# Will this change to a Trainium2 kernel pass its check?

The kernel runs 3 model parts in a row (qwen306, citri, f5) on the 8 cores of one Trainium2 chip. It is written with Tile and Bass and kept as a source tree under src/, which a build step joins into one file. The check builds it, runs it in the instruction-level simulator with the race detector on, and compares the outputs with a reference. The source before the change passes.

## The change

~~~diff
--- a/src/citri/gate.py
+++ b/src/citri/gate.py
@@ -18,8 +18,9 @@
     n = COLS[b]
     with Section(k, f"citri_gate{b}") as s:
         y = [biased(k, s, b, half) for half in range(2)]
-        s.sp.need(y[0])
-        k.stream.pump(s, fill)
+        if fill:
+            s.sp.need(y[0])
+            k.stream.pump(s, fill)
         half = s.dve(nc.vector.tensor_scalar(out=t["lsh"][:, b, :], in0=c.span(f"ls{b}"), scalar1=0.5, scalar2=None, op0=ALU.mult))
         if b == 0:
             y = [blank_outside(k, s, y[i], 3 * i) for i in range(2)]
--- a/src/citri/mix.py
+++ b/src/citri/mix.py
@@ -11,8 +11,7 @@
     for i in range(10 * part, 10 * part + 10):
         m = s.dve(k.nc.vector.tensor_scalar(out=k.t[f"dg{b}"][:, i, :], in0=k.consts.ident[:], scalar1=k.consts.col(f"taps{b}", i), scalar2=None, op0=ALU.mult))
     s.ends_at(m, k.t[f"dg{b}"], k.consts.cols[1], k.consts.ident)
-def mix(k, b, x):
-    block(k, b)
+def sums(k, x):
     x.all_gather((k.t["parts"][:], k.t["part"][:], "R p f -> S p R f"))
 def y_of(k, b, i, n):
     at = (COLS[b] + 1) * (i // 3)
--- a/src/citri/output.py
+++ b/src/citri/output.py
@@ -3,13 +3,16 @@
 from src.citri.config import CT
 from src.common.mm import turn_blocks
 from src.common.order import Section
+from src.qwen306.config import PIECES
 ACT = mybir.ActivationFunctionType
 def own_rows(k):
-    nc, t, c, ar, y0 = k.nc, k.t, k.consts, k.arena, k.q["y0all"]
+    nc, t, c, ar = k.nc, k.t, k.consts, k.arena
     with Section(k, "own_rows") as s:
         turned = s.pe(turn_blocks(s, ar.bank16(6), [t["y1T"][:, i, :] for i in range(CT)]))
-        m = s.act(nc.scalar.copy(y0[:, 0], k.q["y0n"][:]))
-        s.ends_at(m, y0, k.q["y0n"])
+        for i, (c0, c1) in enumerate(PIECES):
+            m = s.act(nc.scalar.copy(k.q[f"y0all{i}"][:, 0], k.q["y0n"][:, c0:c1]))
+            s.ends_at(m, k.q[f"y0all{i}"])
+        s.ends_at(m, k.q["y0n"])
         s.act.need(turned)
         m = s.act(nc.scalar.copy(t["y1all"][0:88, 0], ar.bank16(6)[0:88, 0:768]))
         nc.scalar.preload_act_table(ACT.Exp)
--- a/src/citri/plan.py
+++ b/src/citri/plan.py
@@ -30,7 +30,7 @@
     "diag": (21440, [P, 92], F32),
     "y1T": (21824, [P, 6, 88], BF16),
 }
-IN_RING = {"y1all": (54528, [P, 8, 768], BF16)}
+IN_RING = {"y1all": (33024, [P, 8, 768], BF16)}
 ELSEWHERE = {"cup12": WORK + 36864, "cdown10": WORK + 43008}
 def loads(ins):
     def cut(k):
--- a/src/common/exchange.py
+++ b/src/common/exchange.py
@@ -38,11 +38,13 @@
     def to_zero(self, *moves, sem=0):
         for arm, rank, route in self.arms():
             if not rank:
-                self.cc.wait_entry_barrier(synchronizes=[out[:, 1:] for out, _ in moves])
-            for got, (out, src) in zip(self.cc.sems[sem:], moves):
+                self.cc.wait_entry_barrier(synchronizes=[out[:, 1:] for move in moves for out, _ in move])
+            for got, move in zip(self.cc.sems[sem:], moves):
                 if rank:
-                    self.cc.remote_dma(out[:, rank], src, remote_sem=got, **route(0))
+                    for out, src in move:
+                        self.cc.remote_dma(out[:, rank], src, remote_sem=got, **route(0))
                 else:
                     peers = [logical_to_physical_core_id(arm.logical + r, arm.node_id_4) for r in range(1, 8)]
-                    self.cc.wait_inc(got, sum(route(0, frm=p)["dma_engine_mask"].bit_count() for p in peers), acquire=[out[:, 1:]])
+                    inc = sum(route(0, frm=p)["dma_engine_mask"].bit_count() for p in peers)
+                    self.cc.wait_inc(got, inc * len(move), acquire=[out[:, 1:] for out, _ in move])
 
--- a/src/qwen306/config.py
+++ b/src/qwen306/config.py
@@ -8,4 +8,5 @@
 SCALE = 0.088388348
 A_TILES, B_TILES = (3, 4, 5, 6), (7, 0, 1, 2)
 WARM = 6
+PIECES = (0, 384), (384, 768), (768, 1024)
 
--- a/src/qwen306/output.py
+++ b/src/qwen306/output.py
@@ -1,8 +1,13 @@
 from src.common import kit
+from src.qwen306.config import B_TILES, PIECES
+def rows(k, lo, hi):
+    return [(k.q[f"y0all{i}"][lo:hi], k.q["y0n"][lo:hi, c0:c1]) for i, (c0, c1) in enumerate(PIECES)]
 def store(k):
-    nc, y, out = k.nc, k.q["y0all"], k.outs[0]
+    nc, out = k.nc, k.outs[0]
     with k.tc.If(k.rank(kit.SP) == 0):
-        nc.sync.dma_start(out=out[384:896, :].rearrange("(r t) d -> t r d", t=64), in_=y[0:64])
-        for j, tile in enumerate((7, 0, 1, 2)):
-            nc.sync.dma_start(out=out[128 * tile : 128 * tile + 128, :].rearrange("(r t) d -> t r d", t=16), in_=y[64 + 16 * j : 80 + 16 * j])
+        for i, (c0, c1) in enumerate(PIECES):
+            y = k.q[f"y0all{i}"]
+            nc.sync.dma_start(out=out[384:896, c0:c1].rearrange("(r t) d -> t r d", t=64), in_=y[0:64])
+            for j, tile in enumerate(B_TILES):
+                nc.sync.dma_start(out=out[128 * tile : 128 * tile + 128, c0:c1].rearrange("(r t) d -> t r d", t=16), in_=y[64 + 16 * j : 80 + 16 * j])
 
--- a/src/qwen306/plan.py
+++ b/src/qwen306/plan.py
@@ -1,5 +1,5 @@
 from src.common.arena import BF16, F32, P
-from src.qwen306.config import GROUPS
+from src.qwen306.config import GROUPS, PIECES
 QKV = (("q", 0, 256), ("k", 256, 128), ("v", 384, 128))
 TABLE = {
     **{f"xin{i}": (2048 * i, [P, 1024], BF16) for i in range(8)},
@@ -40,7 +40,7 @@
     "y0T": (31232, [P, 8, 128], BF16),
     "y0n": (33280, [P, 1024], BF16),
 }
-IN_RING = {"y0all": (33024, [P, 8, 1024], BF16)}
+IN_RING = {f"y0all{i}": (at, [P, 8, c1 - c0], BF16) for i, (at, (c0, c1)) in enumerate(zip((54784, 60928, 122368), PIECES))}
 def loads(ins):
     def cut(k):
         return lambda t: t[:].rearrange("p (k n) -> p k n", k=k)
--- a/src/schedule.py
+++ b/src/schedule.py
@@ -2,7 +2,7 @@
 from src.citri import halo
 from src.citri import plan as cplan
 from src.citri.gate import gate
-from src.citri.mix import mix
+from src.citri.mix import block, sums
 from src.common.arena import KEEP
 from src.common.exchange import exchange
 from src.common.kit import ACT, DVE, SP
@@ -53,33 +53,36 @@
 def citri(k):
     t, f = k.t, k.f
     with exchange(k, t["parts"][:]) as x:
-        mix(k, 0, x)
-    gate(k, 0, "fup2", lambda s: setup.condition(k, s))
+        block(k, 0)
+        sums(k, x)
+    gate(k, 0, "fup3", lambda s: setup.condition(k, s))
     mod = (f["mod"][:].rearrange("p (r f) -> p r f", r=8), f["modS"][:], "R p f -> S p R f")
     entry = [(f[f"hA{i}"][:].rearrange("p r k t -> p r (k t)"), f[f"hS{i}"][:].rearrange("p k t -> p (k t)"), "R p f -> S p R f") for i in range(2)]
     entry.append((f["rsA"][:], f["rsS"][:], "R p f -> S p R f"))
-    with exchange(k, t["parts"][:], *(out for out, _, _ in (mod, *entry)), sems=5) as x:
+    y0 = [qwen_output.rows(k, lo, lo + 64) for lo in (0, 64)]
+    with exchange(k, t["parts"][:], *(out for out, _, _ in (mod, *entry)), *(out[:, 1:] for half in y0 for out, _ in half), sems=7) as x:
         x.all_gather(mod, sem=1)
-        mix(k, 1, x)
-        gate(k, 1, "fdown0", lambda s: setup.prepare(k, s), lambda s, i, ready: setup.mean(k, s, i, ready))
+        block(k, 1)
+        x.to_zero(y0[0], sem=5)
+        sums(k, x)
+        x.to_zero(y0[1], sem=6)
+        gate(k, 1, None, lambda s: setup.prepare(k, s), lambda s, i, ready: setup.mean(k, s, i, ready))
         f5_attention.centre(k)
         x.gather_each(*entry[:2], sem=2)
         f5_attention.norm(k)
         x.gather_each(entry[2], sem=4, wait=True)
         citri_output.own_rows(k)
 def f5(k):
-    f = k.f
-    y1, y0a, y0b = ((y, y[:, 0]) for y in (k.t["y1all"][0:88], k.q["y0all"][0:64], k.q["y0all"][64:128]))
-    with exchange(k, f["mA"][:], y1[0][:, 1:], y0a[0][:, 1:], sems=3) as x:
-        x.to_zero(y1, y0a, sem=1)
+    f, y1 = k.f, k.t["y1all"][0:88]
+    with exchange(k, f["mA"][:], y1[:, 1:], sems=2) as x:
+        x.to_zero([(y1, y1[:, 0])], sem=1)
         f5_attention.attention(k)
         x.all_to_all([(f["mA"][:], f["mS"][:])], "R p S t -> S p R t")
     parts = [(f[f"y2all{i}"][:], f[f"y2all{i}"][:, 0]) for i in range(PARTS)]
-    with exchange(k, y0b[0][:, 1:], *(out[:, 1:] for out, _ in parts), stream="out", sems=1 + PARTS) as x:
-        x.to_zero(y0b)
+    with exchange(k, *(out[:, 1:] for out, _ in parts), stream="out", sems=PARTS) as x:
         f5_mlp.mlp(k)
         citri_output.store(k)
         qwen_output.store(k)
-        x.to_zero(*parts, sem=1)
+        x.to_zero(*([part] for part in parts))
     f5_output.store(k)
 
~~~

## Review

The change moves the gathers of y0all from the f5 section into the citri section and alters both fill arguments of gate. Starting from the hunk in src/schedule.py: in what order do the sections run, and which pump fills surround the citri gates?

~~~text
$ cat -n src/schedule.py | sed -n '1,80p'
1	from src.citri import output as citri_output
2	from src.citri import halo
3	from src.citri import plan as cplan
4	from src.citri.gate import gate
5	from src.citri.mix import mix
6	from src.common.arena import KEEP
7	from src.common.exchange import exchange
8	from src.common.kit import ACT, DVE, SP
9	from src.f5 import attention as f5_attention
10	from src.f5 import mlp as f5_mlp
11	from src.f5 import output as f5_output
12	from src.f5 import plan as fplan
13	from src.f5 import setup
14	from src.f5.config import PARTS
15	from src.qwen306 import mlp as qmlp
16	from src.qwen306 import output as qwen_output
17	from src.qwen306 import plan as qplan
18	from src.qwen306.attention import Woven
19	from src.qwen306.oproj import own_x
20	from src.qwen306.start import start, vectors
21	def plans(k):
22	    plan = k.arena.plan
23	    k.q = plan(qplan.TABLE, "q") | plan(qplan.IN_RING, "q", 0)
24	    k.t = plan(cplan.TABLE, "c") | plan(cplan.IN_RING, "c", 0)
25	    k.f = plan(fplan.TABLE, "f") | plan(fplan.KEPT, "f", KEEP)
26	    k.stream.plan(qplan.loads(k.ins))
27	    k.stream.plan(cplan.loads(k.ins), cplan.ELSEWHERE)
28	    k.stream.plan(fplan.loads(k.ins))
29	def run(k):
30	    plans(k)
31	    qwen(k)
32	    citri(k)
33	    f5(k)
34	def qwen(k):
35	    q = k.q
36	    start(k)
37	    own_x(k)
38	    k.stream.fill("down2")
39	    vectors(k)
40	    k.stream.fill("cup00")
41	    woven = Woven(k)
42	    for half, stage in (("B", woven.first), ("A", woven.rest)):
43	        with exchange(k, q[f"mixR{half}"][:]) as x:
44	            stage()
45	            x.all_to_all([tuple(q[f"mix{side}{half}"][:].rearrange("p r h t -> p r (h t)") for side in "RS")], "R p S f -> S p R f")
46	    for engines in ((DVE,), (SP, ACT)):
47	        k.rank(*engines)
48	    qmlp.own_pass(k)
49	    with exchange(k, q["partR0"][:], q["partR1"][:], k.t["eA"][:], sems=3) as x:
50	        qmlp.partner_pass(k, x)
51	        qmlp.finish(k, "fwo0")
52	        halo.gather(k, x, 2)
53	def citri(k):
54	    t, f = k.t, k.f
55	    with exchange(k, t["parts"][:]) as x:
56	        mix(k, 0, x)
57	    gate(k, 0, "fup2", lambda s: setup.condition(k, s))
58	    mod = (f["mod"][:].rearrange("p (r f) -> p r f", r=8), f["modS"][:], "R p f -> S p R f")
59	    entry = [(f[f"hA{i}"][:].rearrange("p r k t -> p r (k t)"), f[f"hS{i}"][:].rearrange("p k t -> p (k t)"), "R p f -> S p R f") for i in range(2)]
60	    entry.append((f["rsA"][:], f["rsS"][:], "R p f -> S p R f"))
61	    with exchange(k, t["parts"][:], *(out for out, _, _ in (mod, *entry)), sems=5) as x:
62	        x.all_gather(mod, sem=1)
63	        mix(k, 1, x)
64	        gate(k, 1, "fdown0", lambda s: setup.prepare(k, s), lambda s, i, ready: setup.mean(k, s, i, ready))
65	        f5_attention.centre(k)
66	        x.gather_each(*entry[:2], sem=2)
67	        f5_attention.norm(k)
68	        x.gather_each(entry[2], sem=4, wait=True)
69	        citri_output.own_rows(k)
70	def f5(k):
71	    f = k.f
72	    y1, y0a, y0b = ((y, y[:, 0]) for y in (k.t["y1all"][0:88], k.q["y0all"][0:64], k.q["y0all"][64:128]))
73	    with exchange(k, f["mA"][:], y1[0][:, 1:], y0a[0][:, 1:], sems=3) as x:
74	        x.to_zero(y1, y0a, sem=1)
75	        f5_attention.attention(k)
76	        x.all_to_all([(f["mA"][:], f["mS"][:])], "R p S t -> S p R t")
77	    parts = [(f[f"y2all{i}"][:], f[f"y2all{i}"][:, 0]) for i in range(PARTS)]
78	    with exchange(k, y0b[0][:, 1:], *(out[:, 1:] for out, _ in parts), stream="out", sems=1 + PARTS) as x:
79	        x.to_zero(y0b)
80	        f5_mlp.mlp(k)
~~~

The printed lines gave the section order and the old fills: fup2 at line 57 and fdown0 at line 64; placement came only as plan calls (lines 21-28), without the offsets of the tables. Starting from k.stream.pump in the diff of gate: how does the stream choose the addresses of loads, and what does pump wait for?

~~~text
$ cat -n src/common/stream.py | sed -n '1,80p'
1	from src.common.arena import BF16, P, RING
2	from src.common.order import Section
3	SEMS = 12
4	class Item:
5	    def __init__(self, name, cols, parts):
6	        self.name, self.cols, self.parts = name, cols, parts
7	        self.at = self.t = self.sem = self.mark = self.section = self.freed = None
8	class Stream:
9	    def __init__(self, kit):
10	        self.kit = kit
11	        self.sems = [kit.tc.alloc_semaphore(f"ring{i}") for i in range(SEMS)]
12	        self.items, self.order, self.issued, self.head = {}, [], 0, 0
13	    def plan(self, loads, elsewhere={}):
14	        for name, cols, parts in loads:
15	            self.items[name] = item = Item(name, cols, parts)
16	            item.at, item.sem = elsewhere.get(name), self.sems[len(self.order) % SEMS]
17	            if item.at is None:
18	                item.at = self.head if self.head + 2 * cols <= RING else 0
19	                self.head = item.at + (2 * cols + 31) // 32 * 32
20	            item.t = self.kit.arena.at(f"w_{name}", [P, cols], BF16, item.at)
21	            self.order.append(item)
22	    def overwritten(self, item):
23	        end = item.at + 2 * item.cols
24	        return [o for o in self.order[: self.order.index(item)] if o.at < end and item.at < o.at + 2 * o.cols]
25	    def fill(self, last):
26	        with Section(self.kit, f"stream_{last}") as s:
27	            self.pump(s, last)
28	    def pump(self, s, last, engine=None):
29	        while self.issued < len(self.order):
30	            item = self.order[self.issued]
31	            self.issued += 1
32	            for before in self.overwritten(item):
33	                assert before.freed, f"{item.name} would overwrite {before.name}, still in use"
34	                if before.freed[0] is s:
35	                    s.sp.need(before.freed[1])
36	            for view, src in item.parts:
37	                item.mark = s.dma(item.sem, view(item.t), src, engine)
38	            item.section = s
39	            s.ends_at(item.mark, item.t)
40	            if item.name == last:
41	                return item
42	    def use(self, s, name):
43	        item = self.items[name]
44	        assert item.section is not None, f"{name} is not loaded yet"
45	        return item, (item.mark if item.section is s else None)
46	    def free(self, s, name, mark):
47	        self.items[name].freed = (s, mark)
48	        s.ends_at(mark, self.items[name].t)
~~~

Stream.plan places each load not named in elsewhere at head, wraps at RING, and aligns to 32 bytes; pump asserts only against earlier stream items, not against y0all0-2 or y1all. To place these on real bytes, starting from the names RING, KEEP and WORK: where are pump, fill and free points of the stream?

~~~text
$ grep -rnE 'RING\b|KEEP\b|WORK\b|\.pump\(|\.fill\(|\.free\(|\.use\(|IN_RING|y0all|y1all|y0n|finish\(' src
src/citri/mix.py:53:        items = [k.stream.use(s, f"cup{b}{g}") for g in range(3)]
src/citri/mix.py:103:        downs = [k.stream.use(s, f"cdown{b}{j}") for j in range(3)]
src/citri/mix.py:121:            k.stream.free(s, f"cup{b}{j}", up[j])
src/citri/mix.py:122:            k.stream.free(s, f"cdown{b}{j}", done)
src/citri/output.py:8:    nc, t, c, ar, y0 = k.nc, k.t, k.consts, k.arena, k.q["y0all"]
src/citri/output.py:11:        m = s.act(nc.scalar.copy(y0[:, 0], k.q["y0n"][:]))
src/citri/output.py:12:        s.ends_at(m, y0, k.q["y0n"])
src/citri/output.py:14:        m = s.act(nc.scalar.copy(t["y1all"][0:88, 0], ar.bank16(6)[0:88, 0:768]))
src/citri/output.py:16:        s.ends_at(m, t["y1all"], ar.psum[3])
src/citri/output.py:22:            nc.sync.dma_start(out=out[first : first + 8 * n, :].rearrange("(r t) d -> t r d", t=n), in_=t["y1all"][slot : slot + n])
src/citri/gate.py:22:        k.stream.pump(s, fill)
src/citri/gate.py:31:        w, _ = k.stream.use(s, f"cse{b}")
src/citri/gate.py:59:        k.stream.free(s, f"cse{b}", last)
src/citri/plan.py:2:from src.common.arena import BF16, F32, P, WORK
src/citri/plan.py:33:IN_RING = {"y1all": (54528, [P, 8, 768], BF16)}
src/citri/plan.py:34:ELSEWHERE = {"cup12": WORK + 36864, "cdown10": WORK + 43008}
src/schedule.py:6:from src.common.arena import KEEP
src/schedule.py:23:    k.q = plan(qplan.TABLE, "q") | plan(qplan.IN_RING, "q", 0)
src/schedule.py:24:    k.t = plan(cplan.TABLE, "c") | plan(cplan.IN_RING, "c", 0)
src/schedule.py:25:    k.f = plan(fplan.TABLE, "f") | plan(fplan.KEPT, "f", KEEP)
src/schedule.py:38:    k.stream.fill("down2")
src/schedule.py:40:    k.stream.fill("cup00")
src/schedule.py:51:        qmlp.finish(k, "fwo0")
src/schedule.py:72:    y1, y0a, y0b = ((y, y[:, 0]) for y in (k.t["y1all"][0:88], k.q["y0all"][0:64], k.q["y0all"][64:128]))
src/qwen306/output.py:3:    nc, y, out = k.nc, k.q["y0all"], k.outs[0]
src/qwen306/start.py:11:        k.stream.pump(s, "wq")
src/qwen306/start.py:12:        k.stream.pump(s, "wv", nc.scalar)
src/qwen306/start.py:26:    k.stream.fill("wo3")
src/qwen306/mlp.py:21:            item, loaded = k.stream.use(s, f"{w}{j}")
src/qwen306/mlp.py:30:                k.stream.free(s, f"{w}{j}", done[-1])
src/qwen306/mlp.py:52:    item = [k.stream.use(s, f"down{j}") for j in range(GROUPS)]
src/qwen306/mlp.py:65:            k.stream.pump(s, "cdown10")
src/qwen306/mlp.py:82:        k.stream.pump(s, "cse1")
src/qwen306/mlp.py:94:def finish(k, fill):
src/qwen306/mlp.py:112:        k.stream.pump(s, fill)
src/qwen306/mlp.py:114:            k.stream.free(s, f"down{j}", last)
src/qwen306/mlp.py:120:        out = s.act(nc.scalar.copy(q["y0n"][:], ar.bank16(0)))
src/qwen306/mlp.py:125:        s.ends_at(out, q["y0n"], ar.psum[0])
src/qwen306/plan.py:41:    "y0n": (33280, [P, 1024], BF16),
src/qwen306/plan.py:43:IN_RING = {"y0all": (33024, [P, 8, 1024], BF16)}
(76 lines in all)
~~~

The grep gave the citri uses and frees and showed that finish pumps at src/qwen306/mlp.py:112, and cut off 36 of 76 lines, so the values of RING, KEEP and WORK stay open. Starting from IN_RING in both plan files and the arena import: how are regions laid out, and what ordering does the arena register between overlapping tiles?

~~~text
$ cat -n src/common/arena.py | sed -n '1,80p'
1	from concourse import mybir
2	BF16, F32 = mybir.dt.bfloat16, mybir.dt.float32
3	P = 128
4	RING = 126 * 1024
5	KEEP = RING
6	WORK = KEEP + 8192
7	TOTAL = 207 * 1024
8	class Arena:
9	    def __init__(self, nc, stack):
10	        self.nc = nc
11	        self.base = (nc.sbuf_base + 31) // 32 * 32
12	        stack.enter_context(nc.sbuf_tensor("arena", [P, TOTAL], mybir.dt.uint8))
13	        self.placed = {}
14	        self.warm = self.at("warm", [P, 512], BF16, KEEP + 4480)
15	        self.psum = [nc.alloc_psum_tensor(f"pair{i}", [P, 1024], F32) for i in range(4)]
16	    def at(self, name, shape, dtype, offset):
17	        size = 4 if dtype == F32 else 2
18	        for n in shape[1:]:
19	            size *= n
20	        assert offset + size <= TOTAL, (name, offset, size)
21	        t = self.nc.alloc_sbuf_tensor_at(name, list(shape), dtype, offset=self.base + offset)
22	        self.placed[name] = t
23	        return t
24	    def plan(self, table, prefix, base=WORK):
25	        return {n: self.at(f"{prefix}_{n}", shape, dtype, base + off) for n, (off, shape, dtype) in table.items()}
26	    def bank(self, i):
27	        return self.psum[i // 2][:, (i % 2) * 512 : (i % 2 + 1) * 512]
28	    def bank16(self, i):
29	        return self.bank(i).bitcast(BF16)
~~~

Starting from the TABLE entries y0n and y1T and the IN_RING hunk, read together with the arena: which f5 tiles, kept tiles and f5 weight loads exist in the third plan that the new offsets 54784, 60928, 122368 and 33024 may meet?

~~~text
$ cat -n src/f5/plan.py | sed -n '1,80p'
1	from src.common.arena import BF16, F32, P
2	from src.f5.config import PARTS, WIDE
3	KEPT = {
4	    "turn": (5504, [P, P], BF16),
5	    "cosT": (6144, [P, 512], BF16),
6	    "sinT": (7168, [P, 512], BF16),
7	}
8	TABLE = {
9	    "cnat": (74240, [P, 2, 4, 32], BF16),
10	    "c32": (66048, [32, 2, 512], BF16),
11	    "spread": (68096, [32, P], BF16),
12	    "th": (58880, [P, 8], F32),
13	    "sc16": (58912, [P, 8], BF16),
14	    "modS": (58944, [P, 6], F32),
15	    "mod": (58976, [P, 48], F32),
16	    "mod1": (59168, [P, 16], F32),
17	    "mb": (59232, [P, 16], F32),
18	    "bias": (59296, [P, 3], F32),
19	    "rs": (59328, [P, 1], F32),
20	    "sh16": (59360, [P, 8], BF16),
21	    "wt": (59392, [P, 384], F32),
22	    "xb": (0, [P, 8, 64], F32),
23	    "cen": (2048, [P, 8, 64], F32),
24	    "nrm": (4096, [P, 8, 64], F32),
25	    "sq": (6144, [P, 8, 64], BF16),
26	    **{f"hS{i}": (7168 + 384 * i, [P, 3, 64], BF16) for i in range(2)},
27	    "rsS": (7936, [P, 64], F32),
28	    "rsA": (2048, [P, 8, 64], F32),
29	    **{f"hA{i}": (22880 + 3072 * i, [P, 8, 3, 64], BF16) for i in range(2)},
30	    "qn": (36864, [P, 3, 512], F32),
31	    "qb": (16384, [P, 3, 512], BF16),
32	    "t1": (59392, [P, 2, 512], BF16),
33	    "t2": (61440, [P, 2, 512], BF16),
34	    "qkT": (63488, [P, 2, 512], BF16),
35	    "V": (65536, [P, 4, 128], BF16),
36	    "dg": (70912, [P, 64], F32),
37	    **{f"prob{i}": (20480 + 2048 * i, [P, 2, 512], BF16) for i in range(2)},
38	    "probT": (24576, [P, 2, 1024], BF16),
39	    "stat": (28672, [P, 32], F32),
40	    "mS": (28800, [P, 8, 64], BF16),
41	    "mA": (29824, [P, 8, 64], BF16),
42	    "x2": (30848, [P, 8, 64], F32),
43	    "h2": (66816, [P, 8, 64], BF16),
44	    "hid": (67840, [P, 16, 64], BF16),
45	    "y2T": (69888, [P, 8, 64], BF16),
46	    "x16": (71168, [P, 8, 64], BF16),
47	    **{f"y2all{i}": (36864 + 4096 * i, [64, 8, WIDE], BF16) for i in range(PARTS)},
48	}
49	def loads(ins):
50	    def cut(k, a=0, b=None):
51	        return lambda t: t[:].rearrange("p (k n) -> p k n", k=k)[:, :, a:b]
52	    def rows(w):
53	        return w.rearrange("(k p) n -> p k n", p=P)
54	    out = [(f"fmod{j}", 3072, [(cut(4), rows(ins["f5_w_mod"][512 * j : 512 * (j + 1), :]))]) for j in range(2)]
55	    out.append(("fqkv", 3072, [(cut(8, 128 * j, 128 * (j + 1)), rows(ins[f"f5_w_{n}"])) for j, n in enumerate("qkv")]))
56	    out += [(f"fwo{j}", 4096, [(cut(4), rows(ins["f5_w_o"][512 * j : 512 * (j + 1), :]))]) for j in range(2)]
57	    out += [(f"fup{j}", 4096, [(cut(8), rows(ins["f5_w_up"][:, 512 * j : 512 * (j + 1)]))]) for j in range(4)]
58	    out += [(f"fdown{j}", 4096, [(cut(4), rows(ins["f5_w_down"][512 * j : 512 * (j + 1), :]))]) for j in range(4)]
59	    return out
~~~

The arena places tiles at base plus offset with no overlap check (arena.py:16-23), RING is 129024 bytes, and f5 loads follow fmod0, fmod1, fqkv, fwo, fup, fdown (f5/plan.py:54-58). To fix head before these loads, starting from the hunk in the qwen306 plan: what are the column counts of its loads, and where does y0n lie?

~~~text
$ cat -n src/qwen306/plan.py | sed -n '30,75p'
30	    "x2T": (0, [P, 8, 128], F32),
31	    "sqT": (16384, [P, 8, 128], BF16),
32	    "h2T": (18432, [P, 8, 128], BF16),
33	    "hidO": (20480, [P, 12, 128], BF16),
34	    "hidP": (23552, [P, 12, 128], BF16),
35	    "h2P": (8576, [P, 8, 128], BF16),
36	    "h2S": (14720, [P, 8, 128], BF16),
37	    **{f"part{side}{i}": (at + 3072 * i, [P, (6, 2)[i], 128], F32) for side, at in (("S", 10624), ("R", 70144)) for i in range(2)},
38	    "sil": (26624, [P, 2, 512], F32),
39	    "rb": (30720, [P, 128], F32),
40	    "y0T": (31232, [P, 8, 128], BF16),
41	    "y0n": (33280, [P, 1024], BF16),
42	}
43	IN_RING = {"y0all": (33024, [P, 8, 1024], BF16)}
44	def loads(ins):
45	    def cut(k):
46	        return lambda t: t[:].rearrange("p (k n) -> p k n", k=k)
47	    def rows(w):
48	        return w.rearrange("(k p) n -> p k n", p=P)
49	    out = [(f"w{w}", 8 * n, [(cut(8), ins[f"qwen306_w_{w}"].rearrange("(p k) n -> p k n", k=8))]) for w, _, n in QKV]
50	    for j in range(4):
51	        out.append((f"wo{j}", 4096, [(cut(4), rows(ins["qwen306_w_o"][512 * j : 512 * (j + 1), :]))]))
52	    for j in range(GROUPS):
53	        for w in ("gate", "up"):
54	            out.append((f"{w}{j}", 4096, [(cut(8), rows(ins[f"qwen306_w_{w}"][:, 512 * j : 512 * (j + 1)]))]))
55	    for j in range(GROUPS):
56	        out.append((f"down{j}", 4096, [(cut(4), rows(ins["qwen306_w_down"][512 * j : 512 * (j + 1), :]))]))
57	    return out
~~~

For the second plan, starting from the y1all and ELSEWHERE lines of the diff: what are the column counts of the citri loads, so that head can be carried from the qwen306 loads to the f5 loads, and which citri work tiles lie over y0n at 33280?

~~~text
$ cat -n src/citri/plan.py | sed -n '1,65p'
1	from src.citri.config import EDGE
2	from src.common.arena import BF16, F32, P, WORK
3	TABLE = {
4	    "dg0": (53760, [P, 30, 128], BF16),
5	    "dg1": (61440, [P, 30, 128], BF16),
6	    "xc0": (4096, [P, 6, 96], BF16),
7	    **{f"xc1{i}": (5248 + 192 * i, [P, 96], BF16) for i in range(6)},
8	    "eS": (6400, [P, 2, EDGE], BF16),
9	    "eA": (49152, [P, 12, 2, EDGE], BF16),
10	    "pre0": (8576, [P, 4, 92], F32),
11	    "cen": (10784, [P, 6, 92], F32),
12	    "sq": (35328, [P, 6, 128], BF16),
13	    "pre1": (14112, [P, 4, 92], F32),
14	    "bias": (15616, [P, 12], F32),
15	    "mean": (15680, [P, 92], F32),
16	    "rstd": (10048, [P, 92], F32),
17	    "h": (70080, [P, 6, 94], BF16),
18	    "hid": (71264, [P, 12, 94], BF16),
19	    "yb": (16384, [P, 6, 92], F32),
20	    "x1": (18592, [P, 6, 92], F32),
21	    "sums": (20800, [P, 3, 12], F32),
22	    "part": (20992, [P, 6], F32),
23	    "parts": (21024, [P, 8, 6], F32),
24	    "pool": (21216, [P, 6], F32),
25	    "pool16": (21248, [P, 6], BF16),
26	    "z16": (21280, [P, 1], BF16),
27	    "gate": (21312, [P, 6], F32),
28	    "lsh": (21344, [P, 2, 6], F32),
29	    "rs": (21408, [P, 1], F32),
30	    "diag": (21440, [P, 92], F32),
31	    "y1T": (21824, [P, 6, 88], BF16),
32	}
33	IN_RING = {"y1all": (54528, [P, 8, 768], BF16)}
34	ELSEWHERE = {"cup12": WORK + 36864, "cdown10": WORK + 43008}
35	def loads(ins):
36	    def cut(k):
37	        return lambda t: t[:, 0:3072].rearrange("p (k n) -> p k n", k=k)
38	    def rows(w):
39	        return w.rearrange("(k p) n -> p k n", p=P)
40	    out = []
41	    for b in (0, 1):
42	        for j in range(3):
43	            out.append((f"cup{b}{j}", 3072, [(cut(6), rows(ins[f"citri_w_up{b}"][:, 512 * j : 512 * (j + 1)]))]))
44	        for j in range(3):
45	            out.append((f"cdown{b}{j}", 3072, [(cut(4), rows(ins[f"citri_w_down{b}"][512 * j : 512 * (j + 1), :]))]))
46	        out.append((f"cse{b}", 1344, [
47	            (lambda t: t[:, 0:576].rearrange("p (k n) -> p k n", k=6), rows(ins[f"citri_w_sq{b}"])),
48	            (lambda t: t[0:96, 576:1344], ins[f"citri_w_ex{b}"][:, :]),
49	        ]))
50	    return out
~~~

Citri loads are 3072 or 1344 columns (citri/plan.py:41-49); citri sq starts at 35328, where y0n ends (33280 plus 2048). Hazards so far: new y0all and y1all bytes over stream loads still in use, remote writes not ordered with readers, and y0 semaphore counts. From the to_zero hunk: what does exchange synchronize, and when does it wait?

~~~text
$ cat -n src/common/exchange.py | sed -n '1,70p'
1	from contextlib import contextmanager
2	from concourse import mybir
3	from concourse.replica_groups import CoreAddress, get_dma_mask_from_physical, logical_to_physical_core_id
4	ALL = [list(range(8))]
5	@contextmanager
6	def exchange(k, *outs, stream=None, sems=1):
7	    with k.tc.collective(replica_groups=ALL, shared_outs=list(outs), sems=sems, stream=stream, alternate_barrier_sems=True) as cc:
8	        yield Group(k, cc)
9	class Group:
10	    def __init__(self, k, cc):
11	        self.k, self.cc = k, cc
12	    def all_to_all(self, pairs, pattern, sem=0):
13	        inc = sum(self.cc.remote_dma_broadcast_einops(out, src, remote_sem=self.cc.sems[sem], rearrange=pattern) for out, src in pairs)
14	        self.cc.wait_inc(self.cc.sems[sem], inc, acquire=[out for out, _ in pairs])
15	    def all_gather(self, *moves, sem=0):
16	        inc = sum(self.cc.remote_dma_broadcast_einops(out, src, remote_sem=self.cc.sems[sem], repeat=pattern) for out, src, pattern in moves)
17	        self.cc.wait_inc(self.cc.sems[sem], inc, acquire=[out for out, _, _ in moves])
18	    def gather_each(self, *moves, sem=0, wait=False):
19	        for got, (out, src, pattern) in zip(self.cc.sems[sem:], moves):
20	            inc = self.cc.remote_dma_broadcast_einops(out, src, remote_sem=got, repeat=pattern)
21	            self.cc.wait_inc(got, inc, acquire=[out], block_collective=wait and out is moves[-1][0])
22	    def arms(self):
23	        for arm in self.k.tc.SwitchCoreId([mybir.EngineType.Pool]):
24	            rank, me = arm.logical % 8, arm.pa.phys
25	            def route(to, frm=me, arm=arm, rank=rank):
26	                phys = logical_to_physical_core_id(arm.logical - rank + to, arm.node_id_4)
27	                at = CoreAddress.from_physical(phys)
28	                return dict(pid=at.pnc, routing_id=at.rid, dma_engine_mask=get_dma_mask_from_physical(frm, phys))
29	            yield arm, rank, route
30	    def to_partner(self, *moves):
31	        for _, rank, route in self.arms():
32	            way = route(rank ^ 1)
33	            for sem, (out, src) in zip(self.cc.sems, moves):
34	                self.cc.remote_dma(out, src, remote_sem=sem, **way)
35	            got = way["dma_engine_mask"].bit_count()
36	        for sem, (out, _) in zip(self.cc.sems, moves):
37	            self.cc.wait_inc(sem, got, acquire=[out])
38	    def to_zero(self, *moves, sem=0):
39	        for arm, rank, route in self.arms():
40	            if not rank:
41	                self.cc.wait_entry_barrier(synchronizes=[out[:, 1:] for out, _ in moves])
42	            for got, (out, src) in zip(self.cc.sems[sem:], moves):
43	                if rank:
44	                    self.cc.remote_dma(out[:, rank], src, remote_sem=got, **route(0))
45	                else:
46	                    peers = [logical_to_physical_core_id(arm.logical + r, arm.node_id_4) for r in range(1, 8)]
47	                    self.cc.wait_inc(got, sum(route(0, frm=p)["dma_engine_mask"].bit_count() for p in peers), acquire=[out[:, 1:]])
~~~

Head at the f5 loads also depends on GROUPS (qwen306/plan.py:52-56), and the earlier grep was cut off before f5. Starting from the names fqkv, fmod and the removed fill fdown0: what is GROUPS, and which f5 code uses and frees these loads?

~~~text
$ grep -rnE 'GROUPS =|WIDE.*=|fqkv|fmod|fwo|fup|fdown|stream\.(pump|fill|use|free)|def (condition|prepare|mean|centre|norm|attention|mlp)\b' src
src/citri/mix.py:53:        items = [k.stream.use(s, f"cup{b}{g}") for g in range(3)]
src/citri/mix.py:103:        downs = [k.stream.use(s, f"cdown{b}{j}") for j in range(3)]
src/citri/mix.py:121:            k.stream.free(s, f"cup{b}{j}", up[j])
src/citri/mix.py:122:            k.stream.free(s, f"cdown{b}{j}", done)
src/citri/config.py:4:WIDE = 96
src/citri/gate.py:22:        k.stream.pump(s, fill)
src/citri/gate.py:31:        w, _ = k.stream.use(s, f"cse{b}")
src/citri/gate.py:59:        k.stream.free(s, f"cse{b}", last)
src/schedule.py:38:    k.stream.fill("down2")
src/schedule.py:40:    k.stream.fill("cup00")
src/schedule.py:51:        qmlp.finish(k, "fwo0")
src/schedule.py:57:    gate(k, 0, "fup2", lambda s: setup.condition(k, s))
src/schedule.py:64:        gate(k, 1, "fdown0", lambda s: setup.prepare(k, s), lambda s, i, ready: setup.mean(k, s, i, ready))
src/qwen306/config.py:6:GROUPS = HID // 512
src/qwen306/start.py:11:        k.stream.pump(s, "wq")
src/qwen306/start.py:12:        k.stream.pump(s, "wv", nc.scalar)
src/qwen306/start.py:26:    k.stream.fill("wo3")
src/qwen306/mlp.py:21:            item, loaded = k.stream.use(s, f"{w}{j}")
src/qwen306/mlp.py:30:                k.stream.free(s, f"{w}{j}", done[-1])
src/qwen306/mlp.py:52:    item = [k.stream.use(s, f"down{j}") for j in range(GROUPS)]
src/qwen306/mlp.py:65:            k.stream.pump(s, "cdown10")
src/qwen306/mlp.py:82:        k.stream.pump(s, "cse1")
src/qwen306/mlp.py:112:        k.stream.pump(s, fill)
src/qwen306/mlp.py:114:            k.stream.free(s, f"down{j}", last)
src/qwen306/qkv.py:13:        self.w, self.scaled = {n: k.stream.use(s, f"w{n}")[0].t for n, _, _ in QKV}, {}
src/qwen306/qkv.py:133:            self.k.stream.free(s, f"w{name}", self.pe_q[7])
src/qwen306/oproj.py:23:    need = [k.stream.use(s, f"wo{j}") for j in range(4)]
src/qwen306/oproj.py:45:        k.stream.free(s, f"wo{j}", heads)
src/f5/config.py:7:PARTS, WIDE = 4, 256
src/f5/output.py:7:            (nc.sync, nc.scalar)[part % 2].dma_start(out=out[:, WIDE * part : WIDE * part + WIDE].rearrange("(r t) d -> t r d", t=64), in_=f[f"y2all{part}"][:])
src/f5/mlp.py:8:def mlp(k):
src/f5/mlp.py:13:        wo = [k.stream.use(s, f"fwo{j}") for j in range(2)]
src/f5/mlp.py:30:            k.stream.free(s, f"fwo{j}", last)
src/f5/mlp.py:40:                item, loaded = k.stream.use(s, f"fup{2 * g + i // 4}")
src/f5/mlp.py:48:        downs = [k.stream.use(s, f"fdown{j}") for j in range(4)]
src/f5/mlp.py:71:            k.stream.free(s, f"fup{j}", up)
src/f5/mlp.py:72:            k.stream.free(s, f"fdown{j}", last)
src/f5/setup.py:40:    w = [k.stream.use(s, f"fmod{j}") for j in range(2)]
src/f5/setup.py:46:        k.stream.free(s, f"fmod{j}", last)
src/f5/setup.py:49:def condition(k, s):
(55 lines in all)
~~~

Fills and frees came through f5/setup.py:46 before the list was cut; GROUPS is HID // 512, and in to_zero rank 0 waits for the entry barrier with the given tiles (exchange.py:40-41). fmod0 and fmod1 lie where y0all0 and y0all1 go, so, following setup.py:40 and the condition and prepare calls in the diff: when are they last read, and when is fqkv read?

~~~text
$ cat -n src/f5/setup.py | sed -n '30,95p'
30	    m = s.act(nc.scalar.activation(f["th"][:], cond, ACT.Tanh, scale=0.5))
31	    s.dve.need(m)
32	    m = s.dve(nc.vector.scalar_tensor_tensor(out=f["th"][:], in0=f["th"][:], scalar=1.0, in1=cond, op0=ALU.add, op1=ALU.mult))
33	    s.dve.need(m)
34	    m = s.dve(nc.vector.tensor_scalar(out=f["sc16"][:], in0=f["th"][:], scalar1=0.5, scalar2=None, op0=ALU.mult))
35	    s.ends_at(m, f["th"], f["sc16"], k.consts.cols[2])
36	    return m
37	def modulate(k, s, bank, ready):
38	    f = k.f
39	    s.pe.need(ready)
40	    w = [k.stream.use(s, f"fmod{j}") for j in range(2)]
41	    s.pe.need(*[loaded for _, loaded in w])
42	    for i in range(6):
43	        m = chain(s, k.arena.bank(bank)[:, i : i + 1], [(cols(blocks(w[kk // 4][0].t, 4)[:, kk % 4, :], i), f["sc16"][:, kk : kk + 1]) for kk in range(KT)])
44	    last = s.pe(m)
45	    for j in range(2):
46	        k.stream.free(s, f"fmod{j}", last)
47	    s.ends_at(last, f["sc16"])
48	    return last
49	def condition(k, s):
50	    done = modulate(k, s, 5, silu_cond(k, s))
51	    def keep():
52	        s.dve.need(done)
53	        m = s.dve(k.nc.vector.tensor_tensor(out=k.f["modS"][:], in0=k.arena.bank(5)[:, 0:6], in1=k.consts.span("f5_b_mod"), op=ALU.add))
54	        s.ends_at(m, k.f["modS"], k.consts.cols[2], k.arena.psum[2])
55	    return keep
56	def derived(k, s):
57	    nc, f, c = k.nc, k.f, k.consts
58	    for j, (scale, gate, bias) in enumerate(((SCALE_A, GATE_A, "f5_b_o"), (SCALE_M, GATE_M, "f5_b_down"))):
59	        nc.vector.tensor_scalar(out=f["mod1"][:, 8 * j : 8 * j + 8], in0=f["mod"][:, 8 * scale : 8 * scale + 8], scalar1=1.0, scalar2=None, op0=ALU.add)
60	        m = s.dve(nc.vector.tensor_tensor(out=f["mb"][:, 8 * j : 8 * j + 8], in0=f["mod"][:, 8 * gate : 8 * gate + 8], in1=c.span(bias), op=ALU.mult))
61	    s.ends_at(m, f["mod"], f["mod1"], f["mb"], c.cols[2])
62	    return m
63	def prepare(k, s):
64	    nc, f, c = k.nc, k.f, k.consts
65	    item, loaded = k.stream.use(s, "fqkv")
66	    w, acc = blocks(item.t, KT), k.arena.bank(3)
67	    sh = s.dve(nc.vector.tensor_copy(f["sh16"][:], f["mod"][:, 8 * SHIFT_A : 8 * SHIFT_A + 8]))
68	    s.pe.need(loaded, sh)
69	    for j in range(3):
70	        m = chain(s, acc[:, j : j + 1], [(cols(w[:, kk, :], j), f["sh16"][:, kk : kk + 1]) for kk in range(KT)])
71	    shifted = s.pe(m)
72	    s.dve.need(derived(k, s), shifted)
73	    for j, (n, scale) in enumerate((("q", 1.0), ("k", SCALE), ("v", 1.0))):
74	        m = s.dve(nc.vector.tensor_scalar(out=f["bias"][:, j : j + 1], in0=acc[:, j : j + 1], scalar1=c.col(f"f5_b_{n}"), scalar2=scale, op0=ALU.add, op1=ALU.mult))
75	    s.ends_at(m, f["bias"], k.arena.psum[1], c.cols[2])
76	    s.ends_at(shifted, f["sh16"], item.t)
77	def scale_weights(k, s):
78	    nc, f, m = k.nc, k.f, None
79	    item = k.stream.use(s, "fqkv")[0]
80	    w, gain = blocks(item.t, KT), lambda i: f["mod1"][:, i : i + 1]
81	    for i in range(6):
82	        if i < 2:
83	            s.dve.need(m)
84	            m = s.dve(nc.vector.tensor_scalar(out=f["wt"][:], in0=w[:, i + 6, :], scalar1=gain(i + 6), scalar2=None, op0=ALU.mult))
85	            s.dve.need(m)
86	            m = s.dve(nc.vector.scalar_tensor_tensor(out=w[:, i, :], in0=w[:, i, :], scalar=gain(i), in1=f["wt"][:], op0=ALU.mult, op1=ALU.add))
87	        else:
88	            m = s.dve(nc.vector.tensor_scalar(out=w[:, i, :], in0=w[:, i, :], scalar1=gain(i), scalar2=None, op0=ALU.mult))
89	    s.ends_at(m, item.t, f["wt"], f["mod1"])
90	def mean(k, s, i, ready):
91	    s.pe.need(ready)
92	    for again in range(1 + (i < 2)):
93	        m = k.nc.tensor.matmul(k.arena.bank(2)[:, 0:64], k.consts.ones[:], k.t["y1T"][:, i, 0:64], start=i + again == 0, stop=i == 5)
94	    s.ends_at(s.pe(m), k.arena.psum[1], k.consts.ones)
~~~

fmod is last read by PE in condition, inside gate 0; fqkv is read by PE in prepare (setup.py:65-71) inside gate 1, after to_zero is issued, and rewritten by DVE in scale_weights. Whether y0all1, 60928 to 67072, reaches fqkv hangs on HID. What is HID, and where does Section.ends_at stand?

~~~text
$ grep -rnE '^.*HID.* = |tc\.[a-z_]+\(|def (ends_at|need|dma|scale_weights)|scale_weights\(|tile_(release|critical|section)|critical|reads=|writes=|touch' src
src/citri/config.py:2:HID, HT = 1536, 12
src/main.py:11:    with ExitStack() as stack, tc.manual_schedule():
src/qwen306/config.py:1:D, TOK, HEAD, HID = 1024, 1024, 128, 3072 // 2
src/qwen306/qkv.py:19:            self.scale_weights()
src/qwen306/qkv.py:55:    def scale_weights(self):
src/common/kit.py:11:        self.sems = {n: tc.alloc_semaphore(f"lane_{n}") for n in LANES}
src/common/kit.py:12:        self.loads = [tc.alloc_semaphore(f"load{i}") for i in range(12)]
src/common/stream.py:11:        self.sems = [kit.tc.alloc_semaphore(f"ring{i}") for i in range(SEMS)]
src/common/order.py:12:    def need(self, *marks):
src/common/order.py:27:        self.guard = self.kit.tc.tile_critical(name=self.name, done=self.done)
src/common/order.py:30:    def dma(self, sem, out, in_, engine=None):
src/common/order.py:35:    def ends_at(self, mark, *tensors):
src/common/exchange.py:7:    with k.tc.collective(replica_groups=ALL, shared_outs=list(outs), sems=sems, stream=stream, alternate_barrier_sems=True) as cc:
src/build.py:175:    def needs(a, b, seen):  # whether loading a needs b loaded first
src/f5/config.py:4:HID, HT = 2048, 16
src/f5/setup.py:77:def scale_weights(k, s):
src/f5/attention.py:28:        scale_weights(k, s)
~~~

HID is 1536, so GROUPS is 3 and fqkv starts at 66816: the last 256 bytes of y0all1 lie over fqkv, still to be read in gate 1. Of Section.ends_at only the def line was shown, order.py:35; tile_critical is called at order.py:27. From exchange.py:41 and 47: how do acquire and synchronizes treat overlapping memory?

~~~text
$ grep -rnE 'acquire|synchronizes|shared_outs|overlap|tile_critical|[Uu]ninit|poison|stale|NaN' docs
(library or docs, not printed)
~~~

How acquire and synchronizes treat overlapping memory stays open. The byte overlap of y0all1 with fqkv and the later reads of fqkv are fixed by printed lines. Remaining question for the run: does the check report the read of fqkv after the remote write?

## Verdict

1. The change moves y0 from one ring tile at 33024, gathered in f5, to three tiles gathered in two halves around sums(k, x), after block(k, 1) and before gate 1.
2. Offsets: HID 1536 gives GROUPS 3. Loads wq, wk, wv take 8192 bytes, wo 32768, gate and up 49152, down 24576, so cup00 is at 114688, cup01 at 120832, and cup02 wraps to 0. With cup12 and cdown10 elsewhere, cse1 ends at 54528; fmod0 is there, fmod1 at 60672, fqkv at 66816.
3. y0all1 is 60928 + 6144 = 67072. It covers the first 256 bytes of fqkv: row 7, columns 256 to 384 of y0all1, lie on the first 128 columns of block 0. Rank 7 writes that row on core 0.
4. fqkv is read afterwards by prepare in gate 1 (setup.py:65-71) and by scale_weights (79-88). stream.py:22-35 guards only stream items, arena.py:16-23 checks no overlap. Formerly y0all ended at 49408, below fqkv.
5. fmod is freed in gate 0 (setup.py:46), so y0all0 is likely safe. y0all2 ends at 126464, over cup01, freed in block 0; fup3 ends at 122112. y1all ends at 45312, above fdown3's end 32768. y0n ends at 35328, where citri sq begins.
6. Each half of y0 has its own semaphore and the count is multiplied by three moves; likely sound.
7. Open: whether acquire orders PE after the remote write. Tile likely orders overlapping accesses by address, so PE reads bytes now belonging to y0all1: a bad read. A data race is the open alternative.

Forecast: bad read.

## The check

~~~text
tile_stack_qwen306_citri_f5.py: 34 modules, 1760 lines
E   concourse.bass_interp.WorkerFailure: Worker process crashed during simulation: 1 (exit code 1)
E   Worker 1 raised RuntimeError: Attempt to read data for sbuf tensor timed_kernel/w_fqkv_278 (id: 189) accessed memory that's potentially conflicting with
E     - timed_kernel/q_y0all1_162 (debug: Some(OpDebugInfo(OpDebugInfoData { op_name: None, tensorizer_id: None, filename: Some("tile_stack_qwen306_citri_f5.py"), lineno: Some(24), bass_funcname: Some("common_arena__Arena.at"), kernel_name: Some("test_tile_stack_qwen306_citri_f5:timed_kernel"), 
E    [len(self.mem_ids) = 199]
E   caused by RuntimeError: in instruction I-7910: OpDebugInfo(OpDebugInfoData { op_name: None, tensorizer_id: None, filename: Some("tile_stack_qwen306_citri_f5.py"), lineno: Some(278), bass_funcname: Some("common_mm__chain"), kernel_name: Some("test_tile_stack_qwen306_citri_f5:timed_kernel"), 
1 failed
~~~

## Finding the cause

The check answered the question: a read of w_fqkv met bytes of q_y0all1, through common_mm__chain at joined line 278. A patch can end y0all1 at 66816 without meeting cse1, which ends at 54528. With the fdown0 fill gone from gate 1, which pump in src/f5 now issues fdown0 to fdown3?

~~~text
$ grep -rnE 'pump|fill\(|stream\.|scale_weights|to_zero' src/f5
src/f5/mlp.py:13:        wo = [k.stream.use(s, f"fwo{j}") for j in range(2)]
src/f5/mlp.py:30:            k.stream.free(s, f"fwo{j}", last)
src/f5/mlp.py:40:                item, loaded = k.stream.use(s, f"fup{2 * g + i // 4}")
src/f5/mlp.py:48:        downs = [k.stream.use(s, f"fdown{j}") for j in range(4)]
src/f5/mlp.py:71:            k.stream.free(s, f"fup{j}", up)
src/f5/mlp.py:72:            k.stream.free(s, f"fdown{j}", last)
src/f5/setup.py:40:    w = [k.stream.use(s, f"fmod{j}") for j in range(2)]
src/f5/setup.py:46:        k.stream.free(s, f"fmod{j}", last)
src/f5/setup.py:65:    item, loaded = k.stream.use(s, "fqkv")
src/f5/setup.py:77:def scale_weights(k, s):
src/f5/setup.py:79:    item = k.stream.use(s, "fqkv")[0]
src/f5/attention.py:7:from src.f5.setup import scale_weights
src/f5/attention.py:28:        scale_weights(k, s)
src/f5/attention.py:31:    item, loaded = k.stream.use(s, "fqkv")
src/f5/attention.py:58:    k.stream.pump(s, "fdown3")
src/f5/attention.py:60:    k.stream.free(s, "fqkv", ready[2])
~~~

The call of modulate sits in condition, passed to gate 0 as a function. The patch would place y0all0 and y0all1 exactly on fmod0 and fmod1, so, from src/citri/gate.py in the diff: does gate call that function before gate 1's exchange opens, and where in gate is cse1 read?

~~~text
$ cat -n src/citri/gate.py | sed -n '14,64p'
14	    s.ends_at(m, k.arena.psum[0], k.arena.psum[1])
15	    return m
16	def gate(k, b, fill, during, behind=None):
17	    nc, t, c, ar = k.nc, k.t, k.consts, k.arena
18	    n = COLS[b]
19	    with Section(k, f"citri_gate{b}") as s:
20	        y = [biased(k, s, b, half) for half in range(2)]
21	        if fill:
22	            s.sp.need(y[0])
23	            k.stream.pump(s, fill)
24	        half = s.dve(nc.vector.tensor_scalar(out=t["lsh"][:, b, :], in0=c.span(f"ls{b}"), scalar1=0.5, scalar2=None, op0=ALU.mult))
25	        if b == 0:
26	            y = [blank_outside(k, s, y[i], 3 * i) for i in range(2)]
27	        keep = during(s)
28	        warm(k, s, WARM["pool"], 4)
29	        total = m = s.dve(nc.vector.tensor_reduce(out=t["pool"][:], in_=t["parts"][:].rearrange("p r f -> p f r"), axis=AX.X, op=ALU.add))
30	        s.dve.need(m)
31	        m = s.dve(nc.vector.scalar_tensor_tensor(out=t["pool16"][:], in0=t["pool"][:], scalar=1.0 / POSITIONS, in1=c.span(f"b_down{b}"), op0=ALU.mult, op1=ALU.add))
32	        w, _ = k.stream.use(s, f"cse{b}")
33	        s.pe.need(m)
34	        z = ar.bank(7)[0:96, 0:1]
35	        s.dve.need(s.pe(chain(s, z, [(cols(w.t, i, 96), t["pool16"][:, i : i + 1]) for i in range(CT)])))
36	        m = s.dve(nc.vector.tensor_scalar(out=t["z16"][0:96, :], in0=z, scalar1=c.col(f"b_sq{b}")[0:96, :], scalar2=0.0, op0=ALU.add, op1=ALU.max))
37	        s.pe.need(m)
38	        for i in range(CT):
39	            m = nc.tensor.matmul(ar.bank(7)[:, 8 + i : 9 + i], w.t[0:96, 576 + 128 * i : 704 + 128 * i], t["z16"][0:96, :], start=True, stop=True)
40	        last = s.pe(m)
41	        warm(k, s, WARM["gate"][b], 4)
42	        s.dve.need(last)
43	        ex = m = s.dve(nc.vector.tensor_tensor(out=t["gate"][:], in0=ar.bank(7)[:, 8:14], in1=c.span(f"b_ex{b}"), op=ALU.add))
44	        s.act.need(m)
45	        m = s.act(nc.scalar.activation(t["gate"][:], t["gate"][:], ACT.Tanh, scale=0.5))
46	        s.dve.need(m, half)
47	        m = s.dve(nc.vector.scalar_tensor_tensor(out=t["gate"][:], in0=t["gate"][:], scalar=1.0, in1=t["lsh"][:, b, :], op0=ALU.add, op1=ALU.mult))
48	        s.dve.need(m, *y)
49	        for fine in (False, True) if b == 0 else (False,):
50	            for i in range(CT):
51	                x = t["xc0"][:, i, 2 : 2 + n] if b == 0 else t["x1"][:, i, 2 : 2 + n]
52	                out = t["x1"][:, i, 0:n] if fine else t[f"xc1{i}"][:, 0:n] if b == 0 else t["y1T"][:, i, :]
53	                x1 = s.dve(nc.vector.scalar_tensor_tensor(out=out, in0=t["yb"][:, i, 0:n], scalar=t["gate"][:, i : i + 1], in1=x, op0=ALU.mult, op1=ALU.add))
54	                if b == 0 and not fine:
55	                    s.ends_at(x1, t[f"xc1{i}"])
56	                if behind:
57	                    behind(s, i, x1)
58	        if keep:
59	            keep()
60	        k.stream.free(s, f"cse{b}", last)
61	        s.ends_at(ex, ar.psum[3])
62	        s.ends_at(x1, *(t[x] for x in ("pool", "pool16", "lsh", "z16", "gate", "yb", "x1")), c.cols[1], c.cols[2])
63	        s.ends_at(x1, t["y1T"] if b else t["xc0"])
64	        s.ends_at(total, t["parts"])
~~~

The grep showed the pump up to fdown3 at src/f5/attention.py:58, and gate calls during(s) at line 27, with condition in gate 0; cse1 is read at gate.py:35 and 39, but those lines do not exclude a reader elsewhere. Does the check pass once y0all0 and y0all1 start at 54528 and 60672?

The message names w_fqkv, read by a matmul of common_mm__chain, over bytes of q_y0all1. fqkv starts at 66816, after fmod0 at 54528 and fmod1 at 60672 (6144 bytes each). The IN_RING line of the change puts y0all1 at 60928, so it ends at 67072 and covers the first 256 bytes of fqkv. In the citri section to_zero sends y0 to core 0, where rank 7's row lands on those bytes; prepare in gate 1 then reads fqkv (setup.py:65-71). fmod0 and fmod1 are freed in gate 0 (setup.py:46), and cse1 ends at 54528. Starting y0all0 at 54528 and y0all1 at 60672 makes them cover exactly fmod0 and fmod1, between cse1 and fqkv. y0all2 at 122368 lies above fup3, which ends at 122112.

~~~diff
--- a/src/qwen306/plan.py
+++ b/src/qwen306/plan.py
@@ -40,7 +40,7 @@
     "y0T": (31232, [P, 8, 128], BF16),
     "y0n": (33280, [P, 1024], BF16),
 }
-IN_RING = {f"y0all{i}": (at, [P, 8, c1 - c0], BF16) for i, (at, (c0, c1)) in enumerate(zip((54784, 60928, 122368), PIECES))}
+IN_RING = {f"y0all{i}": (at, [P, 8, c1 - c0], BF16) for i, (at, (c0, c1)) in enumerate(zip((54528, 60672, 122368), PIECES))}
 def loads(ins):
     def cut(k):
         return lambda t: t[:].rearrange("p (k n) -> p k n", k=k)
~~~

The kernel should pass: y0all1 ends at 66816, where fqkv begins, so prepare and scale_weights should find the loaded weights. The early gathers and the fup3 fill stay as the change set them. A point not proven by the lines read is the ordering that Tile gives the remote writes over fmod0, fmod1 and cup01.

~~~text
tile_stack_qwen306_citri_f5.py: 34 modules, 1760 lines
Relative error of output 0 in the simulator: 3.079e-03
Relative error of output 1 in the simulator: 3.588e-03
Relative error of output 2 in the simulator: 4.451e-03
1 passed
~~~

## Why

In src/qwen306/plan.py the change placed y0all1 at 60928 with 6144 bytes, so it ended at 67072, while the stream load fqkv begins at 66816. The shared 256 bytes lie in row 7 of y0all1, which to_zero fills on core 0 from rank 7; the change moved that transfer ahead of gate 1, where prepare reads fqkv. The failing run named w_fqkv and q_y0all1 at common_mm__chain. With the starts of y0all0 and y0all1 both moved down by 256 bytes, the check passed; the runs do not isolate y0all1's own shift. In these runs the kernel failed where a y0 tile received by to_zero covered bytes of fqkv before its read in gate 1, and passed where no y0 tile covered fqkv.

Read before the verdict: src/schedule.py:1-80, src/common/stream.py:1-80, src/common/arena.py:1-80, src/f5/plan.py:1-80, src/qwen306/plan.py:30-75, src/citri/plan.py:1-65, src/common/exchange.py:1-70, src/f5/setup.py:30-95.
